# Will this change to a Trainium2 kernel pass its check?

The kernel runs 3 model parts in a row (t5enc, olmod, granited) on the 8 cores of one Trainium2 chip. It is written with Tile and Bass and kept as a source tree under src/, which a build step joins into one file. The check builds it, runs it in the instruction-level simulator with the race detector on, and compares the outputs with a reference. The source before the change passes.

## The change

~~~diff
--- a/src/common/exchange.py
+++ b/src/common/exchange.py
@@ -3,7 +3,7 @@
 from src.common.types import CORES, ENG, GROUPS
 SLOTS = "R p f -> S p R f"
 STACK = "R p f -> S (R p) f"
-RING = 20
+RING = 22
 def halves(t, n, first=0):
     return lambda half: t[first + n * half : first + n * (half + 1)]
 def _whole(tiles):
@@ -26,10 +26,7 @@
         self.cc.wait_entry_barrier(synchronizes=_whole(landing))
     def close(self):
         assert self.used == self.sends, (self.used, self.sends)
-        if any(self.slots):
-            for _ in self.tc.SwitchCoreId([ENG.Pool], n=128):
-                for i in range(len(self.slots)):
-                    self._await_slot(i)
+        self.settle_slots()
         self.guard.__exit__(None, None, None)
         self.cc = self.guard = None
     def _sem(self):
@@ -39,6 +36,12 @@
         if self.slots[i]:
             source, n = self.slots[i]
             self.cc.wait_inc(self.cc.sems[self.sends + i], n, acquire_for_writing=[source[:]], block_collective=True)
+    def settle_slots(self):
+        if any(self.slots):
+            for _ in self.tc.SwitchCoreId([ENG.Pool], n=128):
+                for i in range(len(self.slots)):
+                    self._await_slot(i)
+            self.slots = [None] * len(self.slots)
     def gather(self, every, mine, pattern=SLOTS):
         sem = self._sem()
         inc = self.cc.remote_dma_broadcast_einops(every, mine, remote_sem=sem, repeat=pattern)
@@ -64,8 +67,8 @@
         if read is not None:
             self.slots[slot] = mine, len(sends)
         self.cc.wait_inc(sem, len(sends), acquire=[every[:]])
-    def gather_pairs(self, every, source, target, rows=32):
-        self.pairs(every, lambda peer, half: source(half), target, rows)
+    def gather_pairs(self, every, source, target, rows=32, mine=None):
+        self.pairs(every, lambda peer, half: source(half), target, rows, mine=mine)
     def gather_parity(self, every, mine, rows):
         quarter = lambda t, part: t[32 * part : 32 * (part + 1)]
         place = lambda rank, part: quarter(every, part)[:, rank // 2, :]
@@ -76,11 +79,11 @@
         self.pairs(every, lambda peer, half: part(mine, half, peer), place, rows, pair_peers, mine)
     def gather_rows(self, every, mine, n):
         half = n // 2
-        self.gather_pairs(every, halves(mine, half), lambda rank, h: halves(every, half)(h)[:, rank, :], rows=half)
+        self.gather_pairs(every, halves(mine, half), lambda rank, h: halves(every, half)(h)[:, rank, :], half, mine)
     def stack_row(self, every, mine):
         n = mine.shape[1] // 2
         part = lambda t, h: t[:, n * h : n * (h + 1)]
-        self.gather_pairs(every, lambda h: part(mine, h), lambda rank, h: part(every[rank : rank + 1, :], h), rows=1)
+        self.gather_pairs(every, lambda h: part(mine, h), lambda rank, h: part(every[rank : rank + 1, :], h), 1, mine)
     def to_rank0(self, target, mine):
         if not self.parts:
             self.far, self.read = self._sem(), self._sem()
--- a/src/common/handover.py
+++ b/src/common/handover.py
@@ -1,7 +1,7 @@
 import concourse.bass as bass
 from src.common.types import I32, OWN
 def columns_to_rows(exchange, rows, mine):
-    exchange.gather(rows[:], mine[: rows.shape[0], :])
+    exchange.gather_rows(rows, mine, rows.shape[0])
 def halves_to_columns(nc, out, banks, halves, n, ident):
     flat, chunks, c = halves[:].rearrange("p r n -> p (r n)"), out.shape[1], 0
     rows = 64 + n
--- a/src/olmod/plan.py
+++ b/src/olmod/plan.py
@@ -16,9 +16,9 @@
     "z_mine": place(I.at + PAGE, PAGE),
     "gate": places(8192, F.at, F.at + 16384, K.at, L.at),
     "up": places(8192, F.at + 8192, M.at, K.at + 8192, L.at + 8192),
-    "down": place(A.at, 8192, 3),
-    "down_f": place(B.at, PAGE, 2),
-    "x1n": place(B.at + 2 * PAGE, PAGE),
+    "down": places(8192, A.at, A.at + 8192, B.at),
+    "down_f": places(PAGE, A.at + 16384, B.at + 8192),
+    "x1n": place(A.end - PAGE, PAGE),
     "res": place(B.at + 3 * PAGE, 2048),
     "sg": place(B.at + 4 * PAGE, PAGE),
     "xn": place(J.at, PAGE),
--- a/src/olmod/stages.py
+++ b/src/olmod/stages.py
@@ -92,6 +92,7 @@
     ex, n = k.exchange, B // 2
     part = lambda peer, half: halves(k.z_mine, n)(half)[:, NL * peer : NL * (peer + 1)]
     ex.pairs(k.z_all, part, lambda rank, half: halves(k.z_all, n)(half)[:, rank, :], rows=n)
+    ex.settle_slots()
     first_residual_rows(k)
     ex.settle(k.ss_mine, k.a_mine, k.b_mine, k.z_mine)
     idle("settle", "first keys")
--- a/src/t5enc/config.py
+++ b/src/t5enc/config.py
@@ -14,7 +14,7 @@
 SQUARE_GROUPS = ((0, 2), (2, 5), (5, 8))
 WEIGHT_CUTS = (0, 2, 4, 8, 12, 16)
 GROUP = CORES // 2
-SLOTS = 3
+SLOTS = 5
 SUMS = ((0,), (1, 2), (3, 4, 5))
 OUTPUT_PIECES = 8
 def input_shard_spec():
--- a/src/t5enc/norm.py
+++ b/src/t5enc/norm.py
@@ -53,8 +53,11 @@
     sum_partitions(k.nc, sp[:], [k.sq[half, m][:] for m in range(2)], k.const["ones"][:, 0:1])
     own = k.sb("ssown", [1, 2, HALF], BF16)
     split(k.nc, own[:, 0, :], own[:, 1, :], sp[:])
-    flat = lambda t: t[:].rearrange("r c t -> r (c t)")
-    k.exchange.gather(flat(k.ssall[half]), flat(own), STACK)
+    if half:
+        k.exchange.stack_row(k.ssall[half], own)
+    else:
+        flat = lambda t: t[:].rearrange("r c t -> r (c t)")
+        k.exchange.gather(flat(k.ssall[half]), flat(own), STACK)
 def rstd_chain(k, half):
     tp = k.ps("tot", [P, TH], F32)
     for i in range(TH):
--- a/src/t5enc/oproj.py
+++ b/src/t5enc/oproj.py
@@ -1,3 +1,4 @@
+from src.common.exchange import halves
 from src.common.matmul import accumulate
 from src.common.types import ACT, ALU, BF16, CORES, F32, P
 from src.t5enc.config import HALF, TH
@@ -17,7 +18,11 @@
     cols = slice(half * HALF, (half + 1) * HALF)
     own = k.x1g[:, m, cols]
     nc.vector.tensor_scalar(out=own, in0=acc[:], scalar1=k.gT2[:, m : m + 1], scalar2=None, op0=ALU.mult)
-    k.exchange.gather(k.x1all[half][:, m, :, :], own)
+    if half:
+        place = lambda rank, h: halves(k.x1all[1], 64)(h)[:, m, rank, :]
+        k.exchange.gather_pairs(k.x1all[1], lambda h: own[64 * h : 64 * (h + 1)], place, rows=8, mine=k.x1g)
+    else:
+        k.exchange.gather(k.x1all[0][:, m, :, :], own)
     sq = k.sb("sq", [P, HALF], BF16, slot=m)
     nc.scalar.activation(sq[:], acc[:], ACT.Square)
     nc.scalar.copy(k.x1res[:, m, cols], acc[:])
--- a/src/t5enc/output.py
+++ b/src/t5enc/output.py
@@ -11,7 +11,7 @@
     return [k.recv[g] for g in groups]
 def open_outputs(k, landing):
     swaps = alloc_swaps(k, len(SUMS) - 1)
-    k.exchange.open([k.yall, *swaps, *landing], sends=3 + len(landing), stream="out")
+    k.exchange.open([k.yall, *swaps, *landing], sends=3 + len(landing), stream="out", slots=1)
     k.exchange.ready(landing)
 def down_part(k, n):
     nc = k.nc
~~~

## Review

The diff alters the send-slot bookkeeping in src/common/exchange.py, moves broadcasts onto pairs, and moves "down", "down_f" and "x1n" in src/olmod/plan.py. From the first hunk: how do open, _sem, _await_slot, gather and pairs in src/common/exchange.py assign semaphores and slots, and what does the mine argument guard?

~~~text
$ cat -n src/common/exchange.py | sed -n '1,80p'
1	import concourse.bass as bass
2	from src.common.peers import FAR_ENGINES, pair_peers, parity_peers, peers_of, rank_of
3	from src.common.types import CORES, ENG, GROUPS
4	SLOTS = "R p f -> S p R f"
5	STACK = "R p f -> S (R p) f"
6	RING = 20
7	def halves(t, n, first=0):
8	    return lambda half: t[first + n * half : first + n * (half + 1)]
9	def _whole(tiles):
10	    return [t[:] for t in tiles]
11	class Exchange:
12	    def __init__(self, tc):
13	        self.tc = tc
14	        self.cc = self.guard = None
15	        self.sends = self.used = self.opened = 0
16	        self.parts = []
17	    def open(self, landing, sends, stream=None, slots=0):
18	        assert self.cc is None
19	        sems = sends + slots if self.opened else RING
20	        self.slots = [None] * slots
21	        self.turn = 0
22	        self.guard = self.tc.collective(replica_groups=GROUPS, shared_outs=_whole(landing), sems=sems, stream=stream)
23	        self.cc = self.guard.__enter__()
24	        self.sends, self.used, self.opened = sends, 0, self.opened + 1
25	    def ready(self, landing):
26	        self.cc.wait_entry_barrier(synchronizes=_whole(landing))
27	    def close(self):
28	        assert self.used == self.sends, (self.used, self.sends)
29	        if any(self.slots):
30	            for _ in self.tc.SwitchCoreId([ENG.Pool], n=128):
31	                for i in range(len(self.slots)):
32	                    self._await_slot(i)
33	        self.guard.__exit__(None, None, None)
34	        self.cc = self.guard = None
35	    def _sem(self):
36	        self.used += 1
37	        return self.cc.sems[self.used - 1]
38	    def _await_slot(self, i):
39	        if self.slots[i]:
40	            source, n = self.slots[i]
41	            self.cc.wait_inc(self.cc.sems[self.sends + i], n, acquire_for_writing=[source[:]], block_collective=True)
42	    def gather(self, every, mine, pattern=SLOTS):
43	        sem = self._sem()
44	        inc = self.cc.remote_dma_broadcast_einops(every, mine, remote_sem=sem, repeat=pattern)
45	        self.cc.wait_inc(sem, inc, acquire=[every])
46	    def _send(self, arm, sem, targets, rows, read=None):
47	        transfers = []
48	        for pa, engine, source, target in targets:
49	            to = bass.Dst(target, rid=pa.rid, pnc=pa.pnc, write_sem=sem.sem)
50	            form = bass.DmaForm("packet", rows=rows)
51	            transfers.append(bass.RemoteDMATransfer(dma_engine_mask=1 << engine, pieces=[([bass.Src(source)], [to])], forms=[form]))
52	        self.cc.remote_dma_fused(transfers, local_sem=read)
53	    def pairs(self, every, source, target, rows=32, peers=peers_of, mine=None):
54	        sem, slot, read = self._sem(), None, None
55	        if mine is not None and self.slots:
56	            slot = self.turn % len(self.slots)
57	            read, self.turn = self.cc.sems[self.sends + slot], self.turn + 1
58	        for arm in self.tc.SwitchCoreId([ENG.Pool], n=128):
59	            if read is not None:
60	                self._await_slot(slot)
61	            rank = rank_of(arm)
62	            sends = [(pa, e, source(peer, h), target(rank, h)) for peer, pa, engines in peers(arm) for h, e in enumerate(engines)]
63	            self._send(arm, sem, sends, rows, read)
64	        if read is not None:
65	            self.slots[slot] = mine, len(sends)
66	        self.cc.wait_inc(sem, len(sends), acquire=[every[:]])
67	    def gather_pairs(self, every, source, target, rows=32):
68	        self.pairs(every, lambda peer, half: source(half), target, rows)
69	    def gather_parity(self, every, mine, rows):
70	        quarter = lambda t, part: t[32 * part : 32 * (part + 1)]
71	        place = lambda rank, part: quarter(every, part)[:, rank // 2, :]
72	        self.pairs(every, lambda peer, part: quarter(mine, part), place, rows, parity_peers, mine)
73	    def swap_in_pair(self, every, mine, rows):
74	        part = lambda t, half, s: t[64 * half : 64 * (half + 1), s % 2, :]
75	        place = lambda rank, half: part(every, half, rank)
76	        self.pairs(every, lambda peer, half: part(mine, half, peer), place, rows, pair_peers, mine)
77	    def gather_rows(self, every, mine, n):
78	        half = n // 2
79	        self.gather_pairs(every, halves(mine, half), lambda rank, h: halves(every, half)(h)[:, rank, :], rows=half)
80	    def stack_row(self, every, mine):
~~~

Lines 53-66 guard a source only when mine is passed and slots is nonempty; the slot semaphores start at index sends, and RING applies to the first open. From open, gather_rows, stack_row and SLOTS in the diff: where does src/ open, close, settle or send, and with which sends and slots?

~~~text
$ grep -rnE '\.open\(|\.close\(|\.settle\(|\.pairs\(|\.gather\(|gather_pairs\(|gather_rows\(|gather_parity\(|swap_in_pair\(|stack_row\(|to_rank0\(|columns_to_rows\(|SLOTS|settle_slots|open_outputs' src
src/olmod/stages.py:36:    k.exchange.stack_row(k.ss_all, k.ss_mine)
src/olmod/stages.py:63:    k.exchange.gather_rows(k.a_all, k.a_mine, B)
src/olmod/stages.py:71:    ex.gather_rows(k.b_all, k.b_mine, B)
src/olmod/stages.py:94:    ex.pairs(k.z_all, part, lambda rank, half: halves(k.z_all, n)(half)[:, rank, :], rows=n)
src/olmod/stages.py:96:    ex.settle(k.ss_mine, k.a_mine, k.b_mine, k.z_mine)
src/olmod/stages.py:102:    ex.gather_pairs(k.d_all, halves(k.d_mine, n), place, rows=n)
src/olmod/stages.py:103:    ex.close()
src/schedule.py:46:        layer.loads.close()
src/schedule.py:67:        columns_to_rows(enc.exchange, olmo.xn, enc.yown[0])
src/schedule.py:78:    enc.exchange.close()
src/schedule.py:80:    t5enc_output.open_outputs(enc, olmo.landing)
src/common/handover.py:3:def columns_to_rows(exchange, rows, mine):
src/common/handover.py:4:    exchange.gather(rows[:], mine[: rows.shape[0], :])
src/common/exchange.py:4:SLOTS = "R p f -> S p R f"
src/common/exchange.py:42:    def gather(self, every, mine, pattern=SLOTS):
src/common/exchange.py:67:    def gather_pairs(self, every, source, target, rows=32):
src/common/exchange.py:68:        self.pairs(every, lambda peer, half: source(half), target, rows)
src/common/exchange.py:69:    def gather_parity(self, every, mine, rows):
src/common/exchange.py:72:        self.pairs(every, lambda peer, part: quarter(mine, part), place, rows, parity_peers, mine)
src/common/exchange.py:73:    def swap_in_pair(self, every, mine, rows):
src/common/exchange.py:76:        self.pairs(every, lambda peer, half: part(mine, half, peer), place, rows, pair_peers, mine)
src/common/exchange.py:77:    def gather_rows(self, every, mine, n):
src/common/exchange.py:79:        self.gather_pairs(every, halves(mine, half), lambda rank, h: halves(every, half)(h)[:, rank, :], rows=half)
src/common/exchange.py:80:    def stack_row(self, every, mine):
src/common/exchange.py:83:        self.gather_pairs(every, lambda h: part(mine, h), lambda rank, h: part(every[rank : rank + 1, :], h), rows=1)
src/common/exchange.py:84:    def to_rank0(self, target, mine):
src/granited/stages.py:31:    k.exchange.open(list(k.landing.values()), sends=4 * LAYERS)
src/granited/stages.py:66:    k.exchange.close()
src/granited/mlp.py:36:    k.exchange.gather_pairs(hg, halves(send, 64), lambda rank, half: halves(hg, 16, 32 * (rank % 4))(half)[:, rank // 4, :])
src/granited/residual.py:30:    k.exchange.gather_pairs(dst, halves(send, 64), place)
src/granited/residual.py:44:    k.exchange.gather_pairs(every, halves(fin, 16), place, rows=16)
src/granited/oproj.py:12:    k.exchange.gather_pairs(mg, lambda half: send[:, half, :], lambda rank, half: halves(mg, 64)(half)[:, rank, :])
src/t5enc/stages.py:4:from src.t5enc.config import FT, GROUP, HALF, PAIRS, SLOTS, T, TH, TT
src/t5enc/stages.py:43:    k.exchange.open([*k.mixall, k.x1all[0], k.ssall[0]], sends=7)
src/t5enc/stages.py:101:    k.exchange.close()
src/t5enc/stages.py:106:    k.exchange.open(tiles, sends=len(tiles) + 1, slots=SLOTS)
src/t5enc/norm.py:57:    k.exchange.gather(flat(k.ssall[half]), flat(own), STACK)
src/t5enc/config.py:17:SLOTS = 3
src/t5enc/output.py:12:def open_outputs(k, landing):
src/t5enc/output.py:14:    k.exchange.open([k.yall, *swaps, *landing], sends=3 + len(landing), stream="out")
(45 lines in all)
~~~

The grep shows opens at src/t5enc/stages.py:43 with sends 7, :106 with slots=SLOTS, and src/t5enc/output.py:14; the grep cut off five of 45 lines. From those opens: which tiles land at line 106?

~~~text
$ cat -n src/t5enc/stages.py | sed -n '36,115p'
36	def open_attention(k):
37	    k.mixown = k.sb("mix", [P, PAIRS, T], BF16)
38	    k.mixall = [k.sb("mixall", [P, PAIRS, CORES, HALF], BF16, slot=h) for h in range(2)]
39	    k.x1all = [k.sb("x1all", [P, 2, CORES, HALF], BF16, slot=0), None]
40	    k.x1g = k.sb("x1g", [P, 2, T], BF16)
41	    k.x1res = k.sb("x1res", [P, 2, T], BF16)
42	    k.ssall = [k.sb("ssall", [CORES, 2, HALF], BF16, slot=h) for h in range(2)]
43	    k.exchange.open([*k.mixall, k.x1all[0], k.ssall[0]], sends=7)
44	    k.at_rank0 = k.nc.sync.partition_id() == 0
45	def attend(k):
46	    fill = k.fill
47	    order = [(half, pair, col) for half in range(2) for pair in range(PAIRS) for col in range(TH)]
48	    u = [Unit(k, i, pair, half, col) for i, (half, pair, col) in enumerate(order)]
49	    def step(i, budget=0.0):
50	        u[i].scores()
51	        if i >= 2:
52	            u[i - 2].transpose()
53	        u[i].softmax()
54	        if i >= 1:
55	            u[i - 1].normalize()
56	        fill.run(budget)
57	    fill.add(project_q(k, 1, 0))
58	    for tt in range(TT):
59	        fill.add(project_v(k, tt))
60	    fill.add(project_q(k, 0, 1))
61	    for i, budget in enumerate((3.2, 3.2, 4.2, 4.2, 1.8, 0.0)):
62	        step(i, budget)
63	    fill.drain()
64	    u[4].transpose()
65	    mix(k, 0, 0)
66	    fill.add(project_q(k, 1, 1))
67	    u[5].normalize()
68	    u[6].scores()
69	    u[6].bias_max()
70	    fill.run(0.8)
71	    u[5].transpose()
72	    u[6].exp()
73	    fill.run(0.8)
74	    mix(k, 1, 0)
75	    probe = k.sb("probe", [P, 1], BF16)
76	    k.loads.take(behind=k.nc.gpsimd.tensor_copy(probe[:], k.mixall[0][:, 1, CORES - 1, 0:1]))
77	    u[7].scores()
78	    u[7].softmax()
79	    u[6].normalize()
80	    fill.drain()
81	    step(8)
82	    step(9)
83	    for m in range(2):
84	        oproj_part(k, 0, m, 0)
85	        oproj_part(k, 0, m, 1)
86	        finish_x1(k, 0, m)
87	        step(10 + m)
88	    square_sums(k, 0)
89	    mix(k, 0, 1)
90	    k.Rh = k.sb("Rh", [P, T], F32)
91	    u[10].transpose()
92	    u[11].normalize()
93	    first, second = k.first_ffn = ffn_banks(k, 0), ffn_banks(k, 1)
94	    ffn_matmuls(k, 0, 0, "g", first[0], (0,))
95	    ffn_matmuls(k, 0, 1, "g", second[0], (0,))
96	    u[11].transpose()
97	    ffn_matmuls(k, 0, 0, "u", first[1], (0,))
98	    mix(k, 1, 1)
99	    ffn_matmuls(k, 0, 1, "u", second[1], (0,))
100	    rstd_chain(k, 0)
101	    k.exchange.close()
102	def feed_forward(k, landing, beside, first_rows):
103	    k.hidall = [[k.sb("hidall", [P, GROUP, HALF], BF16, slot=FT * half + j) for j in range(FT)] for half in range(2)]
104	    k.x1all[1] = k.sb("x1all", [P, 2, CORES, HALF], BF16, slot=1)
105	    tiles = [k.x1all[1], k.ssall[1], *k.hidall[0], *k.hidall[1], *alloc_swaps(k, 0, 1), *landing]
106	    k.exchange.open(tiles, sends=len(tiles) + 1, slots=SLOTS)
107	    first, second = k.first_ffn
108	    ffn_matmuls(k, 0, 0, "g", first[0], (1,))
109	    ffn_matmuls(k, 0, 0, "u", first[1], (1,))
110	    gate_up(k, 0, 1, (1,), second)
111	    rstd_spread(k, 0)
112	    ffn_hidden(k, 0, 0, *first)
113	    ffn_hidden(k, 0, 1, *second)
114	    for m in range(2):
115	        for pair in range(2):
~~~

The same grep shows src/schedule.py:67 sending enc.yown[0] into olmo.xn, then a close at line 78 and open_outputs at line 80, and the new slots=1 there gives a slot to the sends of that stream that pass mine to pairs. From those lines: in which order do the encoder's and olmod's steps run around each collective?

~~~text
$ cat -n src/schedule.py | sed -n '30,105p'
30	    t5enc.attend(enc)
31	    t5enc_output.alloc_outputs(enc)
32	    early = {-1: 7, 1: 4, 3: 4}
33	    first_loads = lambda j: olmo.loads.take(early.get(j, 0), behind=enc.last_mm)
34	    olmod.alloc_x(olmo)
35	    t5enc.feed_forward(enc, [olmo.xn, olmo.ss_all], first_loads, lambda j: first_rows(enc, olmo, j))
36	    late = idle_work(enc, gran)
37	    idle = lambda *names: [late.pop(name)() for name in names]
38	    encoder_to_olmo(enc, olmo)
39	    olmod.attend(olmo, idle)
40	    olmod.feed_forward(olmo, idle)
41	    olmo_to_granite(olmo, gran, idle)
42	    gran.loads.beside = t5enc_output.store_outputs(enc, enc.nc.sync)
43	    granited.run(gran, olmo.res)
44	    assert not late, list(late)
45	    for layer in (enc, olmo, gran):
46	        layer.loads.close()
47	def idle_work(enc, gran):
48	    def rows(g):
49	        t5enc_output.finish_rows(enc, g)
50	        t5enc_output.send_outputs(enc, g)
51	    return {f"part {n}": lambda n=n: t5enc_output.down_part(enc, n) for n in range(TH, TT)} | {
52	        "rows 1": lambda: rows(1),
53	        "rows 2": lambda: rows(2),
54	        "small loads": lambda: granited_inputs.load_small(gran),
55	        "first loads": lambda: gran.loads.take(START),
56	        "constants": lambda: granited.prepare(gran),
57	        "rotations": lambda: granited_consts.build_rotations(gran),
58	        "settle": lambda: t5enc_output.settle_outputs(enc),
59	        "first keys": lambda: granited.while_scattered(gran),
60	        "more keys": lambda: granited.while_gathered(gran),
61	    }
62	def first_rows(enc, olmo, j):
63	    if j == 1:
64	        t5enc_output.down_part(enc, 0)
65	    if j == 3:
66	        t5enc_output.finish_rows(enc, 0)
67	        columns_to_rows(enc.exchange, olmo.xn, enc.yown[0])
68	        olmod_inputs.load_rows(olmo)
69	        olmod_consts.build_constants(olmo)
70	        olmod_consts.build_attention_constants(olmo)
71	def encoder_to_olmo(enc, olmo):
72	    for n in range(1, TH):
73	        t5enc_output.down_part(enc, n)
74	    olmo.loads.take(AHEAD)
75	    olmod_consts.build_late_constants(olmo)
76	    enc.nc.scalar.preload_act_table_set("natural_log_exp_and_others")
77	    olmod.project(olmo)
78	    enc.exchange.close()
79	    olmod.alloc_landing(olmo)
80	    t5enc_output.open_outputs(enc, olmo.landing)
81	    t5enc_output.send_outputs(enc, 0)
82	    olmod.alloc_sends(olmo)
83	def olmo_to_granite(olmo, gran, idle):
84	    packed = olmod.finish(olmo, idle)
85	    gran.loads.take(GATHERED, behind=packed)
86	    granited.open_layers(gran)
87	    olmod_output.store(olmo, olmo.nc.sync)
~~~

Stages line 106 shows slots=SLOTS beside landing xn and ss_all, and src/schedule.py:78-80 closes then opens the output stream. Open hazards: source tiles held longer by 5 slots, ring semaphores reused, engine blocking by slot waits, moved olmod bytes. From open's collective and wait_inc: where does the library define them?

~~~text
$ grep -rnE 'def (collective|wait_inc|remote_dma_fused|remote_dma_broadcast_einops|wait_entry_barrier)|acquire_for_writing|sem_ring|_ring|block_collective' lib/concourse
(library or docs, not printed)
~~~

The library grep did not show wait_inc. The diff passes k.x1g and own as mine, and the slot guard uses their tiles; from those names: where are x1g, ssown, yown and their neighbours in src/t5enc placed and written?

~~~text
$ grep -rnE 'gather_parity|swap_in_pair|"ssown"|x1g|yown|"?hidown|x1all|ssall|^FT|^[A-Z] = |"xn"|place\(|places\(' src/t5enc
src/t5enc/stages.py:39:    k.x1all = [k.sb("x1all", [P, 2, CORES, HALF], BF16, slot=0), None]
src/t5enc/stages.py:40:    k.x1g = k.sb("x1g", [P, 2, T], BF16)
src/t5enc/stages.py:42:    k.ssall = [k.sb("ssall", [CORES, 2, HALF], BF16, slot=h) for h in range(2)]
src/t5enc/stages.py:43:    k.exchange.open([*k.mixall, k.x1all[0], k.ssall[0]], sends=7)
src/t5enc/stages.py:104:    k.x1all[1] = k.sb("x1all", [P, 2, CORES, HALF], BF16, slot=1)
src/t5enc/stages.py:105:    tiles = [k.x1all[1], k.ssall[1], *k.hidall[0], *k.hidall[1], *alloc_swaps(k, 0, 1), *landing]
src/t5enc/norm.py:54:    own = k.sb("ssown", [1, 2, HALF], BF16)
src/t5enc/norm.py:57:    k.exchange.gather(flat(k.ssall[half]), flat(own), STACK)
src/t5enc/norm.py:61:        rows = [k.ssall[half][:, c, i * P : (i + 1) * P] for c in range(2)]
src/t5enc/config.py:2:T = 768
src/t5enc/config.py:7:E = 64
src/t5enc/config.py:10:FT = 5
src/t5enc/output.py:7:    k.yown, k.ysum, k.recv = [None] * TT, {}, {}
src/t5enc/output.py:32:        k.exchange.swap_in_pair(k.recv[g], k.ysum[g], rows=16)
src/t5enc/output.py:36:        acc, own = k.ps("own", [P, 2, P], F32, slot=tt), k.sb("yown", [P, DC], BF16, slot=tt)
src/t5enc/output.py:41:        k.yown[tt] = own
src/t5enc/output.py:45:        k.exchange.to_rank0(lambda rank: k.yall[rows, rank - 1, :], k.yown[tt][:])
src/t5enc/output.py:46:        k.nc.gpsimd.dma_start(out=k.out[rows, :DC], in_=k.yown[tt][:])
src/t5enc/inputs.py:23:        t = k.sb(name.replace("_", ""), [P, b - a, DC], BF16, skip=2 * DC * a)
src/t5enc/plan.py:8:    "xraw": place(A.at, 24576),
src/t5enc/plan.py:9:    "mixall": places(12288, A.at + 12288, A.at),
src/t5enc/plan.py:10:    "xgT": place(B.at, 24576),
src/t5enc/plan.py:11:    "wd": place(A.at, 20480),
src/t5enc/plan.py:12:    "wk": place(_QKV, 8192),
src/t5enc/plan.py:13:    "wq": place(_QKV + 8192, 8192),
src/t5enc/plan.py:14:    "wv": place(_QKV + 16384, 8192),
src/t5enc/plan.py:15:    "x1all": places(12288, M.at, C.at),
src/t5enc/plan.py:16:    "gs": place(_QKV + 8192, 4 * HALF, 2),
src/t5enc/plan.py:17:    "us": place(_QKV + 11264, 4 * HALF, 2),
src/t5enc/plan.py:18:    "ge": place(_QKV + 14336, 4 * HALF, 2),
src/t5enc/plan.py:19:    "hid": place(_QKV + 17408, 2 * HALF, 4),
src/t5enc/plan.py:20:    "yown": place(E.at, 512, 6),
src/t5enc/plan.py:21:    "kT": place(_MIX, 3072),
src/t5enc/plan.py:22:    "qT": place(_MIX + 3072, 3072),
src/t5enc/plan.py:23:    "v": place(_MIX + 6144, 3072),
src/t5enc/plan.py:24:    "Z": place(_MIX + 9216, 2 * ZW, 4),
src/t5enc/plan.py:25:    "SB": place(_MIX + 20480, 4 * T, 3),
src/t5enc/plan.py:26:    "P": place(_MIX + 29696, 2 * T, 4),
src/t5enc/plan.py:27:    "PT": place(_MIX + 35840, 4 * TT * HALF, 2),
src/t5enc/plan.py:28:    "warm": place(_MIX + 20480, 1024),
(64 lines in all)
~~~

The plan gives hid four buffers at _QKV + 17408 and yown six, while the slots rise from three to five; gather_parity's caller in t5enc lies beyond the cut. A slot wait may come after a reuse. From ffn_hidden at src/t5enc/stages.py:112: which hid slot does each send take, and what does it write?

~~~text
$ cat -n src/t5enc/ffn.py | sed -n '1,75p'
1	from src.common.activation import gated
2	from src.common.matmul import accumulate
3	from src.common.types import ACT, BF16, CORES, F32, P
4	from src.t5enc.config import HALF, SLABS
5	def ffn_banks(k, j):
6	    return [k.ps("ffn", [P, HALF], F32, slot=2 * j + i) for i in range(2)]
7	def ffn_matmuls(k, half, j, which, acc, parts=(0, 1)):
8	    s, (a, b) = next((s, slab) for s, slab in enumerate(SLABS) if slab[0] <= j < slab[1])
9	    weights = k.wgu[which, s][:, :, j - a :: b - a]
10	    for m in parts:
11	        pairs = [(weights[:, 2 * r + m, :], k.x1all[half][:, m, r, :]) for r in range(CORES)]
12	        k.last_mm = accumulate(k.nc, acc[:], pairs, start=m == 0, stop=m == 1)
13	def ffn_hidden(k, half, j, gate, up):
14	    scratch = [k.sb(name, [P, HALF], F32)[:] for name in ("ge", "gs", "us")]
15	    hid = k.sb("hid", [P, HALF], BF16)
16	    gated(k.nc, hid[:], gate[:], up[:], ACT.Gelu_apprx_tanh, scratch, k.Rh[:, half * HALF : (half + 1) * HALF])
17	    k.exchange.gather_parity(k.hidall[half][j], hid, rows=8)
18	def gate_up(k, half, j, parts=(0, 1), accs=None):
19	    accs = accs or ffn_banks(k, j)
20	    for which, acc in zip("gu", accs):
21	        ffn_matmuls(k, half, j, which, acc, parts)
22	    return accs
23	def gate_up_whole(k, half, j):
24	    ffn_hidden(k, half, j, *gate_up(k, half, j))
~~~

The grep did not print how gather_parity is ordered against the half-1 x1 sends, and src/t5enc/stages.py:114 begins that loop. From that line onward: in which order do finish_x1, square_sums and ffn_hidden run, so that each send's slot among five can be counted against the four hid buffers?

~~~text
$ cat -n src/t5enc/stages.py | sed -n '102,160p'
102	def feed_forward(k, landing, beside, first_rows):
103	    k.hidall = [[k.sb("hidall", [P, GROUP, HALF], BF16, slot=FT * half + j) for j in range(FT)] for half in range(2)]
104	    k.x1all[1] = k.sb("x1all", [P, 2, CORES, HALF], BF16, slot=1)
105	    tiles = [k.x1all[1], k.ssall[1], *k.hidall[0], *k.hidall[1], *alloc_swaps(k, 0, 1), *landing]
106	    k.exchange.open(tiles, sends=len(tiles) + 1, slots=SLOTS)
107	    first, second = k.first_ffn
108	    ffn_matmuls(k, 0, 0, "g", first[0], (1,))
109	    ffn_matmuls(k, 0, 0, "u", first[1], (1,))
110	    gate_up(k, 0, 1, (1,), second)
111	    rstd_spread(k, 0)
112	    ffn_hidden(k, 0, 0, *first)
113	    ffn_hidden(k, 0, 1, *second)
114	    for m in range(2):
115	        for pair in range(2):
116	            oproj_part(k, 1, m, pair)
117	        finish_x1(k, 1, m)
118	    third = gate_up(k, 0, 2, (0,))
119	    square_sums(k, 1)
120	    gate_up(k, 0, 2, (1,), third)
121	    ffn_hidden(k, 0, 2, *third)
122	    k.loads.take(behind=k.last_mm)
123	    gate_up_whole(k, 0, 3)
124	    gate_up_whole(k, 0, 4)
125	    beside(-1)
126	    last = ffn_banks(k, 0)
127	    ffn_matmuls(k, 1, 0, "g", last[0])
128	    rstd_chain(k, 1)
129	    ffn_matmuls(k, 1, 0, "u", last[1])
130	    rstd_spread(k, 1)
131	    ffn_hidden(k, 1, 0, *last)
132	    for j in range(1, FT):
133	        gate_up_whole(k, 1, j)
134	        beside(j)
135	        first_rows(j)
~~~

Send order is H0, H1, x1 m0, x1 m1, ss, H2 to H6 in turns 0 to 9; with five slots H2 (turn 5) is awaited at turn 10, yet hid has four buffers, so H6 (turn 9) is to take H2's bytes ahead of that wait. From gather_parity's local_sem and acquire_for_writing: how does Tile treat a reused source whose wait comes later?

~~~text
$ grep -rnE 'acquire_for_writing|local_sem|open send|still reading|source tile|released tile' docs
(library or docs, not printed)
~~~

The docs grep pointed to docs/trainium-docs/programming-models/02-tile.md:319, which says that neither a Sync dependency made by add_manual_dep nor tc.strict_bb_all_engine_barrier() waits out a send counted by local_sem; it did not show what reuse of its source does. From acquire_for_writing in _await_slot, where does the library treat a source still being read or already given up?

~~~text
$ grep -rnE 'acquire_for_writing|for_writing' lib/concourse
(library or docs, not printed)
~~~

The grep pointed to lib/concourse/tile.py lines 629-644 and 733-801, where acquire_for_writing and the duty of sources are documented, but a grep does not show the outcome. From those lines: what happens if H6 is placed over H2's bytes before wait_inc names H2, a blocked slot or an unordered write?

~~~text
$ cat -n lib/concourse/tile.py | sed -n '625,704p'
(library or docs, not printed)
~~~

Lines 632-647 of lib/concourse/tile.py say that Tile tracks nothing about a local_sem send's end until wait_inc names its sources, so H6 over H2 lacks a guard unless sb holds the slot. From sb in ffn_hidden and place in the t5enc plan: how does src/ allocate, rotate and release the same bytes?

~~~text
$ grep -rnE 'def (sb|ps|place|places|_tile|tile)\b|tile_pool|\.tile\(|\.release|alloc_sbuf|sbuf_tensor|skip_group|overlap|% ?n\b|% ?(len|self|bufs|count)|\.bufs|count\[|alloc_tile|at_addr|offset=|[Tt]ile_critical|class (Memory|Plan|Place|Layer|Kernel)|SbTile|free_tile|tc\.sb' src/common
src/common/handover.py:12:            nc.tensor.matmul(ps[:, i], flat[:rows, c + i :: chunks], both, start=True, stop=True, skip_group_check=True)
src/common/arena.py:9:class Place:
src/common/arena.py:12:def place(at, size, slots=1):
src/common/arena.py:14:def places(size, *at):
src/common/arena.py:28:        self.sbuf = stack.enter_context(tc.tile_pool(name="arena", bufs=1))
src/common/arena.py:29:        self.psum = stack.enter_context(tc.tile_pool(name="banks", bufs=1, space=bass.MemoryType.PSUM))
src/common/arena.py:36:        return self.sbuf.tile(shape, dtype, name=label, tag=label, offset=at)
src/common/arena.py:39:        return self.psum.tile(shape, dtype, name=label, tag=label, offset=bank * BANK_BYTES)
src/common/arena.py:40:class Plan:
src/common/arena.py:47:            slot = self.turn[kind, name] = (self.turn.get((kind, name), -1) + 1) % n
src/common/arena.py:48:        return slot % n
src/common/arena.py:49:    def sb(self, arena, name, shape, dtype, slot=None, skip=0):
src/common/arena.py:55:    def ps(self, arena, name, shape, dtype, slot=None):
src/common/stream.py:36:        with self.tc.tile_critical(name=f"load_{self.name}_{name}_{self.count}", done=done) as section:
src/common/stream.py:38:                lane = self.count % len(self.lanes)
src/common/stream.py:52:        with self.tc.tile_critical(name=f"small_{name}", done={(sem, 16 * len(loads)): tiles}):
src/common/consts.py:18:        nc.tensor.matmul(ps[:, i : i + 1], row, one, start=True, stop=True, skip_group_check=True)
src/common/exchange.py:56:            slot = self.turn % len(self.slots)
src/common/program.py:25:class Layer:
src/common/program.py:33:    def sb(self, name, shape, dtype, slot=None, skip=0):
src/common/program.py:35:    def ps(self, name, shape, dtype, slot=None):
src/common/pipeline.py:9:        guard = self.k.tc.tile_critical(name=f"{self.k.name}_{self.name}", done=self.table)
src/common/norms.py:14:    side_by_side(nc, [out[n * q : n * (q + 1), :] for q in range(4)], steps, skip_group_check=True)
~~~

The grep shows src/common/arena.py:28 and :36 taking sbuf tiles from one tile_pool at explicit offsets and :47 rotating slots modulo n; the bodies that decide release were not shown. H6 thus falls on H2 while its wait lies later on Pool. Does the build find that cycle, or does the run show an unordered write?

## Verdict

1. The change gives t5enc five send slots instead of three and adds guarded sends for x1 half 1 and ssown.
2. By src/t5enc/stages.py:112-134, sends take turns H0 0, H1 1, x1 2 and 3, ss 4, H2 5, H3 6, H4 7, H5 8, H6 9. src/common/exchange.py:56-60 awaits a send five turns later, so H2 is awaited at turn 10, after the send of H6.
3. hid keeps four buffers (src/t5enc/plan.py:19), and src/t5enc/ffn.py:15 allocates H6 over H2, since 6 and 2 agree modulo 4 (arena.py:47). Before, three slots had send k await send k-3, so the buffer's old send was awaited before reuse.
4. Now the wait that names H2 follows H6's send in Pool's arm, H6's send needs H6 written, and H6's tile needs H2 given up after its last access, that wait. This is likely a cycle. H4 and H5 are safe: H0 and H1 are awaited at turns 5 and 6.
5. lib/concourse/tile.py:632-647 tracks nothing about the send's end before wait_inc. If the pool gave up H2 earlier, the outcome would be a data race; the release code was not read, so this stays open.
6. Also open: the ring of 22 semaphores, olmod's moved down, down_f and x1n, and the output stream's slot. The hid cycle weighs most.

Forecast: deadlock.

## The check

~~~text
tile_stack_t5enc_olmod_granited.py: 49 modules, 2395 lines
E   concourse.bass_interp.DeadlockException: Deadlock detected!
E   Tile olmod_k_375_4864 (needed by I-13388, InstRemoteWaitInc from src/common/stream.py:36) is waiting for a slot of tag 'olmod_k_375' (without tag= or offset=, a tile's tag is its name) of pool 'arena' (bufs=1); live tiles on the bytes of that tag's free slots: t5enc_wg1_81_569.
E   Tile t5enc_hid_356_3701 (needed by I-3705, InstTensorTensor from src/common/activation.py:18) is waiting for a slot of tag 't5enc_hid_356' (without tag= or offset=, a tile's tag is its name) of pool 'arena' (bufs=1); live tiles on the bytes of that tag's free slots: t5enc_hid_315_2432.
E   If tiles on the same bytes must be live at the same time, give one of them other bytes, for example with offset= or a larger ring window.
Core 0 deadlocked waiting for tile slot olmod_k_375_4864 (space=SB, bytes=524288, tag=Some("olmod_k_375_arena_95")) in I-13388
Core 0 deadlocked waiting for tile slot t5enc_hid_356_3701 (space=SB, bytes=98304, tag=Some("t5enc_hid_356_arena_95")) in I-3705
(cores stuck: [0]; every core's waits and its program are in check.log)
1 failed
~~~

## Finding the cause

The build found a deadlock: t5enc_hid_356 waits for the bytes of t5enc_hid_315 before src/common/activation.py:18, which agrees with H6 over H2. A second wait names olmod_k_375 and t5enc_wg1. From hid in src/t5enc/plan.py: which bytes lie behind its four buffers, and is there room for more?

~~~text
$ cat -n src/t5enc/plan.py | sed -n '1,70p'
1	from src.common.arena import pack, place, places
2	from src.common.spans import A, B, C, D, E, F, G, H, I, J, K, L, M, N, O, Q, S
3	from src.t5enc.config import FT, HALF, T, TT, ZW
4	_QKV = C.at + 4096
5	_MIX = F.at
6	assert J.end == K.at == _MIX + 54272
7	PLACES = {
8	    "xraw": place(A.at, 24576),
9	    "mixall": places(12288, A.at + 12288, A.at),
10	    "xgT": place(B.at, 24576),
11	    "wd": place(A.at, 20480),
12	    "wk": place(_QKV, 8192),
13	    "wq": place(_QKV + 8192, 8192),
14	    "wv": place(_QKV + 16384, 8192),
15	    "x1all": places(12288, M.at, C.at),
16	    "gs": place(_QKV + 8192, 4 * HALF, 2),
17	    "us": place(_QKV + 11264, 4 * HALF, 2),
18	    "ge": place(_QKV + 14336, 4 * HALF, 2),
19	    "hid": place(_QKV + 17408, 2 * HALF, 4),
20	    "yown": place(E.at, 512, 6),
21	    "kT": place(_MIX, 3072),
22	    "qT": place(_MIX + 3072, 3072),
23	    "v": place(_MIX + 6144, 3072),
24	    "Z": place(_MIX + 9216, 2 * ZW, 4),
25	    "SB": place(_MIX + 20480, 4 * T, 3),
26	    "P": place(_MIX + 29696, 2 * T, 4),
27	    "PT": place(_MIX + 35840, 4 * TT * HALF, 2),
28	    "warm": place(_MIX + 20480, 1024),
29	    "junk": place(_MIX + 23552, 1536),
30	    "junk2": place(_MIX + 35840, 1536),
31	    "hidall": places(3072, *(F.at + 3072 * j for j in range(FT)), *(B.at + 3072 * j for j in range(FT))),
32	    "ysum0": place(A.at + 20480, 1024),
33	    "ysum1": place(A.at + 21504, 2048),
34	    "ysum2": place(A.at + 20480, 3072),
35	    "recv0": place(A.end - 1024, 1024),
36	    "recv1": place(B.end - 5120, 2048),
37	    "recv2": place(B.end - 3072, 3072),
38	    "Rh": place(H.at, 3072),
39	    "wg0": place(L.at, 8192),
40	    "wu0": place(L.at + 8192, 8192),
41	    "wg1": place(K.at, 8192),
42	    "wu1": place(K.at + 8192, 8192),
43	    "wg2": place(K.at + 16384, 4096),
44	    "wu2": place(K.at + 20480, 4096),
45	    "wo": place(N.at, 8192),
46	}
47	PLACES |= pack(
48	    [(O.at, S.end)],
49	    {
50	        "xsl": 3072, "x1res": 3072, "mix": 3072, "x1g": 3072, "R": 3072, "sq": (768, 2), "flip": 256, "gT": 64, "gT2": 32,
51	        "gv": 256, "gv2": 512, "ss": 96, "ms": 32, "rstd": 32, "rstdh": 32, "hi": (32, 2), "lo": (32, 2), "mhalf": 32,
52	        "total": 32, "ssown": 1536, "ssall0": 1536, "nmax": (32, 4), "rsum": (32, 4), "probe": 32, "newton": (32, 3),
53	    },
54	)
55	assert PLACES["sq"].slots[-1] + 768 == Q.end and D.end == E.at and G.end == H.at
56	PLACES["ssall"] = places(1536, *PLACES.pop("ssall0").slots, *PLACES["R"].slots)
57	BANKS = {
58	    "warm": (2,),
59	    "gains": (3, 4),
60	    "R": (4, 5),
61	    "k": (0, 1, 2, 3),
62	    "xT": (4, 5, 6, 7),
63	    "acc": (7, 6),
64	    "S": (0, 2),
65	    "PT": (4, 5),
66	    "ss": (6, 4),
67	    "tot": (7,),
68	    "ffn": (0, 1, 2, 3),
69	    "down": (4, 5, 6, 5, 3, 2),
70	    "own": (5, 6, 7, 5, 6, 7),
~~~

The deadlock names tiles of the arena pool, whose rotation src/common/arena.py:47 holds. From that line: how do place and Plan.sb turn a tile name into an offset and a buffer, so that a changed number of hid buffers can be checked against its bytes?

~~~text
$ cat -n src/common/arena.py | sed -n '1,62p'
1	import math
2	from dataclasses import dataclass
3	import concourse.bass as bass
4	from src.common.spans import SHARED
5	from src.common.types import P, size_of
6	BANK_BYTES = 2048
7	BANKS = 8
8	@dataclass(frozen=True)
9	class Place:
10	    slots: tuple
11	    size: int
12	def place(at, size, slots=1):
13	    return Place(tuple(at + i * size for i in range(slots)), size)
14	def places(size, *at):
15	    return Place(at, size)
16	def pack(spans, sizes):
17	    spans, out = [list(s) for s in spans], {}
18	    for name, size in sizes.items():
19	        size, slots = size if isinstance(size, tuple) else (size, 1)
20	        size = -(-size // 32) * 32
21	        span = next((s for s in spans if s[1] - s[0] >= size * slots), None)
22	        assert span, f"no room for {name} ({size} x {slots}): {spans}"
23	        out[name] = place(span[0], size, slots)
24	        span[0] += size * slots
25	    return out
26	class Arena:
27	    def __init__(self, tc, stack):
28	        self.sbuf = stack.enter_context(tc.tile_pool(name="arena", bufs=1))
29	        self.psum = stack.enter_context(tc.tile_pool(name="banks", bufs=1, space=bass.MemoryType.PSUM))
30	        self.made = 0
31	    def _label(self, name):
32	        self.made += 1
33	        return f"{name}_{self.made}"
34	    def sbuf_tile(self, name, shape, dtype, at):
35	        label = self._label(name)
36	        return self.sbuf.tile(shape, dtype, name=label, tag=label, offset=at)
37	    def psum_tile(self, name, shape, dtype, bank):
38	        label = self._label(name)
39	        return self.psum.tile(shape, dtype, name=label, tag=label, offset=bank * BANK_BYTES)
40	class Plan:
41	    def __init__(self, prefix, places, banks):
42	        self.prefix, self.places, self.banks, self.turn = prefix, places, banks, {}
43	        for name, p in places.items():
44	            assert all(at % 32 == 0 and 0 <= at and at + p.size <= SHARED.at for at in p.slots), (prefix, name, p)
45	    def take(self, kind, name, slot, n):
46	        if slot is None:
47	            slot = self.turn[kind, name] = (self.turn.get((kind, name), -1) + 1) % n
48	        return slot % n
49	    def sb(self, arena, name, shape, dtype, slot=None, skip=0):
50	        where = self.places[name]
51	        size = math.prod(shape[1:]) * size_of(dtype)
52	        assert shape[0] <= P and skip + size <= where.size, f"{self.prefix}.{name}: {skip} + {size} bytes in {where}"
53	        at = where.slots[self.take("sb", name, slot, len(where.slots))] + skip
54	        return arena.sbuf_tile(f"{self.prefix}_{name}", shape, dtype, at)
55	    def ps(self, arena, name, shape, dtype, slot=None):
56	        ring = self.banks[name]
57	        size = math.prod(shape[1:]) * size_of(dtype)
58	        bank = ring[self.take("ps", name, slot, len(ring))]
59	        assert bank * BANK_BYTES + size <= BANKS * BANK_BYTES, f"{self.prefix}.{name}: bank {bank} + {size} bytes"
60	        return arena.psum_tile(f"{self.prefix}_ps_{name}", shape, dtype, bank)
~~~

The output names t5enc_hid and olmod_k waits, and the region symbols behind hid's _QKV are to be known. From _QKV, C.at and M.at in src/t5enc/plan.py: where do the regions begin and end, and which olmod or granited tiles are placed in them?

~~~text
$ grep -rnE '_QKV|\b[CMKE]\.(at|end)|Region|region\(|^[A-M](, [A-M])* = ' src
src/olmod/config.py:2:B = 48
src/olmod/plan.py:7:_KEYS = _pages(G) + [M.at + 8192] + _pages(L) + _pages(K)[:4]
src/olmod/plan.py:11:    "wqkv": places(8192, I.at, N.at, M.at),
src/olmod/plan.py:17:    "gate": places(8192, F.at, F.at + 16384, K.at, L.at),
src/olmod/plan.py:18:    "up": places(8192, F.at + 8192, M.at, K.at + 8192, L.at + 8192),
src/olmod/plan.py:26:    "d_mine": place(E.at + 3072, 544),
src/olmod/plan.py:27:    "ss_all": place(E.at + 3072, 384),
src/olmod/plan.py:45:PLACES |= pack([(E.at + 3072 + 544, E.end)], {"perm_f": 384, "mask_a": 64, "eps": 32})
src/common/spans.py:17:A = _span(24576)
src/common/spans.py:18:B = _span(20480)
src/common/spans.py:19:C = _span(16384)
src/common/spans.py:20:D = _span(8192)
src/common/spans.py:21:E = _span(4096)
src/common/spans.py:22:F = _span(24576)
src/common/spans.py:23:G = _span(12288)
src/common/spans.py:24:H = _span(3072)
src/common/spans.py:25:I = _span(8192)
src/common/spans.py:26:J = _span(6144)
src/common/spans.py:27:K = _span(24576)
src/common/spans.py:28:L = _span(16384)
src/common/spans.py:29:M = _span(12288)
src/common/types.py:11:D = 2048
src/granited/config.py:6:E = 64
src/granited/plan.py:6:    "wq": places(8192, K.at + 16384, K.at),
src/granited/plan.py:7:    "wo": places(8192, K.at + 8192, B.at + 8192),
src/granited/plan.py:11:    "wkv": place(M.at + 8192, 4096),
src/granited/plan.py:18:    "wd": places(8192, F.at + 16384, M.at, C.at, C.at + 8192),
src/t5enc/config.py:7:E = 64
src/t5enc/plan.py:4:_QKV = C.at + 4096
src/t5enc/plan.py:6:assert J.end == K.at == _MIX + 54272
src/t5enc/plan.py:12:    "wk": place(_QKV, 8192),
src/t5enc/plan.py:13:    "wq": place(_QKV + 8192, 8192),
src/t5enc/plan.py:14:    "wv": place(_QKV + 16384, 8192),
src/t5enc/plan.py:15:    "x1all": places(12288, M.at, C.at),
src/t5enc/plan.py:16:    "gs": place(_QKV + 8192, 4 * HALF, 2),
src/t5enc/plan.py:17:    "us": place(_QKV + 11264, 4 * HALF, 2),
src/t5enc/plan.py:18:    "ge": place(_QKV + 14336, 4 * HALF, 2),
src/t5enc/plan.py:19:    "hid": place(_QKV + 17408, 2 * HALF, 4),
src/t5enc/plan.py:20:    "yown": place(E.at, 512, 6),
src/t5enc/plan.py:41:    "wg1": place(K.at, 8192),
(44 lines in all)
~~~

Spans C and D hold 24576 bytes and hid starts at C.at + 21504, so its 4 * 768 bytes end at E.at, where yown begins: no room behind. In B, hidall takes 15360 of 20480 bytes and recv1 begins at B.end - 5120. From that gap: which other tiles name B?

~~~text
$ grep -rnE '\bB\.(at|end)|_pages\(B|^PAGE|PAGE =|\(B\)' src
src/olmod/plan.py:4:PAGE = 4096
src/olmod/plan.py:19:    "down": places(8192, A.at, A.at + 8192, B.at),
src/olmod/plan.py:20:    "down_f": places(PAGE, A.at + 16384, B.at + 8192),
src/olmod/plan.py:22:    "res": place(B.at + 3 * PAGE, 2048),
src/olmod/plan.py:23:    "sg": place(B.at + 4 * PAGE, PAGE),
src/granited/plan.py:7:    "wo": places(8192, K.at + 8192, B.at + 8192),
src/granited/plan.py:20:assert A.end == B.at
src/granited/plan.py:23:    [Q.whole, (B.at + 16384, B.end)],
src/t5enc/plan.py:10:    "xgT": place(B.at, 24576),
src/t5enc/plan.py:31:    "hidall": places(3072, *(F.at + 3072 * j for j in range(FT)), *(B.at + 3072 * j for j in range(FT))),
src/t5enc/plan.py:36:    "recv1": place(B.end - 5120, 2048),
src/t5enc/plan.py:37:    "recv2": place(B.end - 3072, 3072),
~~~

The gap at B.end - 5120 serves recv1, recv2 and perhaps early olmod tiles. From swap_in_pair at src/t5enc/output.py:32: where in down_part and finish_rows is a swap sent, and when do alloc_swaps and open_outputs allocate recv1 and recv2?

~~~text
$ cat -n src/t5enc/output.py | sed -n '1,60p'
1	from src.common.matmul import accumulate
2	from src.common.pipeline import Pipeline
3	from src.common.types import BF16, CORES, F32, P
4	from src.t5enc.config import DC, FT, GROUP, OUTPUT_PIECES, SUMS, T, TH, TT
5	def alloc_outputs(k):
6	    k.yall = k.nc.dram_tensor("t5enc_rows", [T, CORES - 1, DC], BF16)
7	    k.yown, k.ysum, k.recv = [None] * TT, {}, {}
8	def alloc_swaps(k, *groups):
9	    for g in groups:
10	        k.recv[g] = k.sb(f"recv{g}", [P, 2, len(SUMS[g]) * DC], BF16)
11	    return [k.recv[g] for g in groups]
12	def open_outputs(k, landing):
13	    swaps = alloc_swaps(k, len(SUMS) - 1)
14	    k.exchange.open([k.yall, *swaps, *landing], sends=3 + len(landing), stream="out", slots=1)
15	    k.exchange.ready(landing)
16	def down_part(k, n):
17	    nc = k.nc
18	    (half, t), g = divmod(n, TH), next(g for g, tiles in enumerate(SUMS) if n in tiles)
19	    i = SUMS[g].index(n)
20	    if i == 0:
21	        k.ysum[g] = k.sb(f"ysum{g}", [P, 2, len(SUMS[g]) * DC], BF16)
22	    acc = k.ps("down", [P, 2, DC], F32, slot=n)
23	    with Pipeline(k, f"down_{n}") as pipe:
24	        pipe.done("summed", *k.hidall[half], k.wd)
25	        pipe.done("stored", acc, k.ysum[g])
26	        rows = slice(t * P, (t + 1) * P)
27	        hidden = [(k.hidall[half][j][:, r, rows], k.wd[:, r * FT + j, :]) for j in range(FT) for r in range(GROUP)]
28	        pipe.signal(accumulate(nc, acc[:].rearrange("t s d -> t (s d)"), hidden), "summed")
29	        pipe.wait(nc.vector, "summed")
30	        pipe.signal(nc.vector.tensor_copy(k.ysum[g][:, :, i * DC : (i + 1) * DC], acc[:]), "stored")
31	    if n == SUMS[g][-1]:
32	        k.exchange.swap_in_pair(k.recv[g], k.ysum[g], rows=16)
33	def finish_rows(k, g):
34	    nc, ident = k.nc, k.const["ident"][:]
35	    for i, tt in enumerate(SUMS[g]):
36	        acc, own = k.ps("own", [P, 2, P], F32, slot=tt), k.sb("yown", [P, DC], BF16, slot=tt)
37	        for m in range(2):
38	            sums = [(ident, k.recv[g][:, s, i * DC + m : (i + 1) * DC : 2]) for s in range(2)]
39	            accumulate(nc, acc[:, m, :], [(k.x1res[:, m, tt * P : (tt + 1) * P], ident), *sums])
40	        nc.vector.tensor_copy(own[:].rearrange("t (q m) -> t m q", m=2), acc[:])
41	        k.yown[tt] = own
42	def send_outputs(k, g):
43	    for tt in SUMS[g]:
44	        rows = slice(tt * P, (tt + 1) * P)
45	        k.exchange.to_rank0(lambda rank: k.yall[rows, rank - 1, :], k.yown[tt][:])
46	        k.nc.gpsimd.dma_start(out=k.out[rows, :DC], in_=k.yown[tt][:])
47	def settle_outputs(k):
48	    k.exchange.settle_rank0(k.yall[:])
49	def store_outputs(k, queue):
50	    flat = k.yall[:].rearrange("t r d -> t (r d)")
51	    def piece(rows):
52	        kw = dict(cond=k.at_rank0, bounds_check="skip_entire_dma")
53	        return lambda: queue.dma_start(out=k.out[rows, DC:], in_=flat[rows], **kw)
54	    n = T // OUTPUT_PIECES
55	    return [piece(slice(n * i, n * (i + 1))) for i in range(OUTPUT_PIECES)]
~~~

The bytes behind recv1 may also be taken by prefetched olmod weights, and the deadlock names olmod_k_375 among its waits. From the placements hunk in src/olmod/plan.py: which olmod tiles lie in B from its offset 15360 on?

~~~text
$ cat -n src/olmod/plan.py | sed -n '1,60p'
1	from src.common.arena import pack, place, places
2	from src.common.spans import A, B, C, D, E, F, G, H, I, J, K, L, M, N, O, Q, S
3	from src.olmod.config import AHEAD, NG
4	PAGE = 4096
5	def _pages(span):
6	    return [span.at + PAGE * g for g in range(span.size // PAGE)]
7	_KEYS = _pages(G) + [M.at + 8192] + _pages(L) + _pages(K)[:4]
8	_VALUES = _pages(K)[4:] + _pages(D) + _KEYS[:-AHEAD]
9	assert len(_KEYS) == len(_VALUES) == NG
10	PLACES = {
11	    "wqkv": places(8192, I.at, N.at, M.at),
12	    "k": places(PAGE, *_KEYS),
13	    "v": places(PAGE, *_VALUES),
14	    "kt": place(F.at, PAGE, 6),
15	    "wo": place(I.at, 8192),
16	    "z_mine": place(I.at + PAGE, PAGE),
17	    "gate": places(8192, F.at, F.at + 16384, K.at, L.at),
18	    "up": places(8192, F.at + 8192, M.at, K.at + 8192, L.at + 8192),
19	    "down": places(8192, A.at, A.at + 8192, B.at),
20	    "down_f": places(PAGE, A.at + 16384, B.at + 8192),
21	    "x1n": place(A.end - PAGE, PAGE),
22	    "res": place(B.at + 3 * PAGE, 2048),
23	    "sg": place(B.at + 4 * PAGE, PAGE),
24	    "xn": place(J.at, PAGE),
25	    "gains": place(S.end - 1024, 1024),
26	    "d_mine": place(E.at + 3072, 544),
27	    "ss_all": place(E.at + 3072, 384),
28	    "e": place(N.at, 4352),
29	    "et": place(N.at + 4352, 3264),
30	    "x1t": place(N.at, 1536),
31	    "mt_all": place(N.at + 1536, 1536),
32	    "junk": place(N.at + 3072, 256, 2),
33	    "hidt": place(N.at + 3584, 384, 2),
34	}
35	PLACES |= pack(
36	    [C.whole], {"a_all": 4096, "b_all": 4160, "z_all": 4096, "d_all": 2080, "a_mine": 512, "b_mine": 544, "ss_m": 32}
37	)
38	PLACES |= pack(
39	    [(J.at + PAGE, J.end), Q.whole, H.whole],
40	    {
41	        "zeros": 1024, "ident_f": 512, "ones_f": 512, "row_b": 1536, "row_g": 1024, "kt_new": 3072, "v_new": 3072,
42	        "mask_b": 1280, "qm": 768, "rot": 512, "perm": 192, "cols": 32,
43	    },
44	)
45	PLACES |= pack([(E.at + 3072 + 544, E.end)], {"perm_f": 384, "mask_a": 64, "eps": 32})
46	PLACES |= pack(
47	    [(O.at, O.at + 3072), (S.at, S.end - 1024)],
48	    {
49	        "xt": 1536, "sq": 384, "ss_mine": 384, "qkg": 768, "vn": 512, "ss_row": 32, "ss_junk": 384, "scales": 32, "mx": 32, "m": 32,
50	        "nb": 32, "sums": 32, "den": 32, "diag_den": 384, "rden": 384, "mixt": 192, "ss_a": 32, "r_a": 32, "diag": 96,
51	        "ss_parts": 32, "hid": (1024, 2),
52	    },
53	)
54	BANKS = {
55	    "tp": (7, 5, 6),
56	    "b": (0, 1, 2, 3, 4),
57	}
~~~

The output.py lines show swap 0 sent in down_part(0) and recv2 allocated at open_outputs after the close, so B.end - 3072 is free of encoder tiles while hid is live; the B lines show olmod's sg and granited's pack there. Do two more hid buffers there remove the cycle with five send slots?

The build reports t5enc_hid_356, needed at src/common/activation.py:18, waiting for bytes on which t5enc_hid_315 is live. The changed SLOTS = 5 in src/t5enc/config.py puts a slot's wait five turns after its send, and the mine argument makes x1 and ssown take turns too. Turns run H0, H1, x1 m0, x1 m1, ss, H2, H3, H4, H5, H6. H2 goes out at turn 5, and _await_slot names it at turn 10, in the swap after H6. hid has four buffers (src/t5enc/plan.py:19), so H6 needs H2's bytes before that wait, while Pool stands at H6's send, which needs H6. With six buffers H8 takes H2's bytes and H9 takes H3's, awaited at turns 10 and 11. The olmod_k wait on t5enc_wg1 is likely a consequence.

~~~diff
--- a/src/t5enc/plan.py
+++ b/src/t5enc/plan.py
@@ -16,7 +16,7 @@
     "gs": place(_QKV + 8192, 4 * HALF, 2),
     "us": place(_QKV + 11264, 4 * HALF, 2),
     "ge": place(_QKV + 14336, 4 * HALF, 2),
-    "hid": place(_QKV + 17408, 2 * HALF, 4),
+    "hid": places(2 * HALF, *(_QKV + 17408 + 2 * HALF * i for i in range(4)), B.end - 3072, B.end - 3072 + 2 * HALF),
     "yown": place(E.at, 512, 6),
     "kT": place(_MIX, 3072),
     "qT": place(_MIX + 3072, 3072),
~~~

The build likely orders all tiles, since H4 and H5 alone use the new bytes and are awaited at turns 12 and 13, before the close and before recv2 is allocated there. The check likely passes, although the ring and the moved olmod tiles were not followed to the end.

~~~text
tile_stack_t5enc_olmod_granited.py: 49 modules, 2395 lines
Relative error of output 0 in the simulator: 4.028e-03
Relative error of output 1 in the simulator: 6.314e-03
Relative error of output 2 in the simulator: 7.215e-03
1 passed
~~~

## Why

With SLOTS = 5 in src/t5enc/config.py and the half-1 x1 and ssown sends also taking turns, hid tile H2 is sent at turn 5 and awaited by _await_slot (src/common/exchange.py) at turn 10, after H6's send at turn 9. With four hid buffers in src/t5enc/plan.py, H6 takes H2's bytes, and H6's send needs H6 written. The build stopped in a deadlock: one t5enc_hid tile waited for bytes on which another was live. Six hid buffers, with five slots kept, passed. The message does not number the tiles as H2 and H6, and no run separates the slot count from the added sends. In these versions hid reuse held where the wait for the buffer's earlier send came at an earlier turn than the new tile's send, and failed where it came at a later one.

Read before the verdict: src/common/exchange.py:1-80, src/t5enc/stages.py:36-115, src/schedule.py:30-105, src/t5enc/ffn.py:1-75, src/t5enc/stages.py:102-160, lib/concourse/tile.py:625-704.
